# Will this change to a Trainium2 kernel pass its check?

The kernel runs 3 model parts in a row (gte, moonl, ernie) on the 8 cores of one Trainium2 chip. It is written with Tile and Bass and kept as a source tree under src/, which a build step joins into one file. The check builds it, runs it in the instruction-level simulator with the race detector on, and compares the outputs with a reference. The source before the change passes.

## The change

~~~diff
--- a/src/common/arena.py
+++ b/src/common/arena.py
@@ -3,16 +3,16 @@
 from src.common.base import BF, F32, P, nbytes
 BANK = 2048
 ZONES = {
-    "const": 11264,
+    "const": 12288,
     "early": 44608,
     "late": 17920,
     "mid": 43136,
     "cache": 33792,
     "act_a": 14080,
-    "act_b": 23040,
+    "act_b": 22016,
 }
 RINGS = {
-    "soft_p": (1280, 3), "soft_t": (1280, 3), "soft_stat": (32, 6), "ln_sq": (1024, 2), "ln_stat": (32, 4),
+    "soft_p": (1280, 3), "soft_t": (1280, 3), "soft_stat": (32, 6), "ln_sq": (1024, 2), "ln_stat": (64, 4),
     "rsqrt": (32, 4), "rope_t": (1536, 2), "rows32": (2048, 3), "rows16": (1024, 2), "ffn_act": (1024, 2), "moonl_kr": (256, 2),
 }
 def room(shape, dtype):
--- a/src/common/attend.py
+++ b/src/common/attend.py
@@ -1,6 +1,7 @@
 from dataclasses import dataclass
 from typing import Any
 from src.common.base import ACTF, ALU, AXIS, BF, F32, P
+from src.common.warm import warm
 @dataclass
 class Tile:
     q: Any
@@ -17,6 +18,8 @@
     pieces = 2 if t.n > 512 else 1
     w = t.n // pieces
     ps = k.arena.banks(t.kind, [P, 2 if t.kind == "pair" else 1, 512], F32)
+    if t.kind == "pair":
+        warm(k, ps[:, 0, :], 1)
     for i in range(pieces):
         k.pe.matmul(ps[0 : t.rows, i, 0:w], lhsT=t.q, rhs=t.kT[:, i * w : (i + 1) * w], start=True, stop=t.diagonal is None)
     if t.diagonal is not None:
--- a/src/common/consts.py
+++ b/src/common/consts.py
@@ -61,6 +61,7 @@
         self.s, self.not_s = self.parity[:, 0:1], self.parity[:, 1:2]
         self.minus_half = arena.sb("minus_half", [P, 1], F32, zone="const")
         self.ones = arena.sb("ones", [1, P], zone="const")
+        self.zeros = arena.sb("zeros", [P, 512], zone="const")
         self.first = (tile[:, 0 : 2 * P], shared[:, 0 : 2 * P])
         self.rest = [(tile[:, 2 * P :], shared[:, 2 * P :]), (ftile[:], f[:, :])]
         self.core = lambda pid: (ptile[:], per[ds(pid * P, P), :])
@@ -70,6 +71,7 @@
         k.dve.tensor_copy(self.s, bits[:])
         k.dve.tensor_scalar(out=self.not_s, in0=self.s, scalar1=-1.0, scalar2=1.0, op0=ALU.mult, op1=ALU.add)
     def fill(self, k):
+        k.dve.memset(self.zeros[:], 0.0)
         k.pool.memset(self.minus_half[:], -0.5)
         k.pool.memset(self.ones[:], 1.0)
 
--- a/src/common/ffn.py
+++ b/src/common/ffn.py
@@ -1,4 +1,5 @@
 from src.common.base import ALU, BF, F32, P
+from src.common.warm import warm
 def gated_down(k, name, wgu, wd, sizes, chunks, xT, f, func, dim, source):
     a, n, nb = k.arena, 8 * f, f // 16
     zone = f"act_{name[-1]}"
@@ -6,6 +7,8 @@
     at = 0
     for m, size in enumerate(sizes):
         ps = a.banks("pair", [P, 2, 512], F32)
+        if m == 0:
+            warm(k, ps[:, 0, :], 6)
         for i in range(2):
             view = ps[0:size, i, 0:n].rearrange("p (r t) -> p r t", r=8)
             for c in range(chunks):
--- a/src/common/norms.py
+++ b/src/common/norms.py
@@ -8,21 +8,22 @@
     k.pool.tensor_tensor(out=root, in0=var, in1=k.c.minus_half[0:rows, :], op=ALU.pow)
     return root
 def layer_norm(k, fold, ps, dim, eps, out):
-    a, n, w = k.arena, fold.rows, fold.width
-    x = a.ring("rows32", [P, 384], F32)[0:n, 0:w]
-    st = a.ring("ln_stat", [P, 3], F32)
-    total, neg, square = (st[0:n, i : i + 1] for i in range(3))
-    k.dve.tensor_scalar(out=x, in0=ps[0:n, 0:w], scalar1=1.0, scalar2=0.0, op0=ALU.mult, op1=ALU.add, accum_out=total)
+    a, n, w, count = k.arena, fold.rows, fold.width, fold.groups
+    st = a.ring("ln_stat", [P, 12], F32)
+    col = lambda i: st[0:n, i : i + 1]
+    k.dve.bn_stats(out=st[0:n, 0:6], in_=ps[0:n, 0:w])
+    k.dve.bn_aggr(out=st[0:n, 6:8], in_=st[0:n, 0:6])
     yield
-    sums = token_sums(k, fold, total)
-    k.dve.tensor_scalar(out=neg, in0=sums[0:n, :], scalar1=-1.0 / dim, scalar2=None, op0=ALU.mult)
-    sq = a.ring("ln_sq", [P, 512], BF)
-    k.act.activation(out=sq[0:n, 0:w], in_=x, func=ACTF.Square, bias=neg, accum_out=square)
+    sums = token_sums(k, fold, st[0:n, 6:8])
+    mean, off, square = col(8), col(9), col(10)
+    k.dve.tensor_scalar(out=mean, in0=sums[0:n, 0:1], scalar1=1.0 / count, scalar2=None, op0=ALU.mult)
+    k.dve.tensor_tensor(out=off, in0=col(6), in1=mean, op=ALU.subtract)
+    k.dve.scalar_tensor_tensor(out=square, in0=off, scalar=off, in1=col(7), op0=ALU.mult, op1=ALU.add)
     yield
     sums = token_sums(k, fold, square)
-    rstd = rsqrt(k, sums[0:n, :], 1.0 / dim, eps)
+    rstd = rsqrt(k, sums[0:n, :], 1.0 / count, eps)
     yield
-    k.dve.tensor_scalar(out=out, in0=x, scalar1=neg, scalar2=rstd, op0=ALU.add, op1=ALU.mult)
+    k.dve.tensor_scalar(out=out, in0=ps[0:n, 0:w], scalar1=mean, scalar2=rstd, op0=ALU.subtract, op1=ALU.mult)
 def rms_norm(k, fold, x, dim, eps, out):
     n, w = fold.rows, fold.width
     sq = k.arena.ring("ln_sq", [P, 512], BF)
--- a/src/common/out.py
+++ b/src/common/out.py
@@ -12,5 +12,5 @@
             for j in range(fold.groups):
                 lo = fold.stride * j + 16 * i + first
                 dst = out[row : row + 8 * m, fold.cols(j)].rearrange("(r a) c -> r a c", a=m)
-                k.stream.load(out=dst, in_=buf[:, lo : lo + m, :])
+                k.sp.dma_start(out=dst, in_=buf[:, lo : lo + m, :])
 
--- /dev/null
+++ b/src/common/warm.py
@@ -0,0 +1,5 @@
+from src.common.base import P
+def warm(k, ps, n):
+    for _ in range(n):
+        k.pe.matmul(ps[:, 0:512], lhsT=k.c.zeros[:, 0:P], rhs=k.c.zeros[:], start=True, stop=True)
+
--- a/src/gte/load.py
+++ b/src/gte/load.py
@@ -1,29 +1,32 @@
 from types import SimpleNamespace
-from src.common.base import ACTF, P
+from src.common.base import ACTF, P, ds
 from src.gte.config import HIDDEN, KC
 def begin(k):
-    a, sp, ins, c = k.arena, k.sp, k.ins, k.c
+    a, sp, pool, ins, c = k.arena, k.sp, k.pool, k.ins, k.c
     g = k.g = SimpleNamespace()
     g.x = a.sb("gte_x", [P, 5, 768], zone="early")
-    g.w3 = a.sb("gte_w3", [P, 3, KC, 192], zone="early")
+    g.w = a.sb("gte_w", [P, 3, KC, P], zone="early")
     g.brow = a.sb("gte_brow", [1, 3, 192], zone="early")
     g.cs = a.sb("gte_cs", [P, 2, 5, 32], zone="early")
     k.act.preload_act_table(ACTF.Exp)
-    sp.dma_start(out=c.first[0], in_=c.first[1])
+    k.act.dma_start(out=c.pid[:], in_=k.nc.partition_id_tensor[0:1, 0:1].broadcast_to([P, 1]))
     w = {n: ins[f"gte_w_{n}"][:, :].rearrange("(c p) n -> p c n", p=P) for n in "kqv"}
     x = ins["gte_x"][P:640, :].rearrange("(b p) n -> p b n", p=P)
+    shared = lambda i: sp.dma_start(out=g.w[:, i, :, 64:128], in_=w["kqv"[i]][:, :, 64:128])
+    sp.dma_start(out=c.first[0], in_=c.first[1])
     sp.dma_start(out=g.x[:, 0, :], in_=x[:, 0, :])
     sp.dma_start(out=g.x[:, 1:3, :], in_=x[:, 1:3, :])
-    sp.dma_start(out=g.w3[:, 0], in_=w["k"])
+    shared(0)
     sp.dma_start(out=g.x[:, 3, :], in_=x[:, 3, :])
     sp.dma_start(out=g.x[:, 4, :], in_=ins["gte_x"][0:P, :])
-    for i, n in ((1, "q"), (2, "v")):
-        sp.dma_start(out=g.w3[:, i], in_=w[n])
-    k.act.dma_start(out=c.pid[:], in_=k.nc.partition_id_tensor[0:1, 0:1].broadcast_to([P, 1]))
+    shared(1)
+    shared(2)
     for i, n in enumerate(("cos", "sin")):
-        k.act.dma_start(out=g.cs[:, i], in_=ins[f"gte_{n}"][:, :].rearrange("(b p) e -> p b e", p=P))
+        pool.dma_start(out=g.cs[:, i], in_=ins[f"gte_{n}"][:, :].rearrange("(b p) e -> p b e", p=P))
+    parity = pool.partition_id() % 2
     for i, n in enumerate("kqv"):
-        k.act.dma_start(out=g.brow[0:1, i, :], in_=ins[f"gte_b_{n}"][:].unsqueeze(0))
+        pool.dma_start(out=g.w[:, i, :, 0:64], in_=w[n][:, :, ds(parity * P, 64)])
+        pool.dma_start(out=g.brow[0:1, i, :], in_=ins[f"gte_b_{n}"][:].unsqueeze(0))
 def weights(k):
     a, ins, g, load = k.arena, k.ins, k.g, k.stream
     g.wo = a.sb("gte_wo", [P, 8, 768], zone="early")
@@ -43,7 +46,7 @@
 def release(k, stage):
     a = k.arena
     if stage == "attention":
-        a.free(*(f"gte_{n}" for n in ("xT", "w3", "brow", "cs", "cosT", "sinT", "kT", "qT", "qsh", "v", "bias", "bv")))
+        a.free(*(f"gte_{n}" for n in ("xT", "w", "brow", "cs", "cosT", "sinT", "kT", "qT", "qsh", "v", "bias", "bv")))
         a.drop_ring("gte_raw")
     elif stage == "mix":
         a.free("gte_x", "gte_wo")
--- a/src/gte/qkv.py
+++ b/src/gte/qkv.py
@@ -1,6 +1,7 @@
 from src.common.base import ACTF, ALU, BF, F32, P
 from src.common.consts import runs
 from src.common.rope import rotate
+from src.common.warm import warm
 from src.gte.config import KC
 def transpose_block(k, b):
     g = k.g
@@ -10,11 +11,6 @@
     cols = slice(b * P, (b + 1) * P)
     k.dve.tensor_copy(g.xT[:, 0:3, cols], pt[:, 0:3, :])
     k.act.copy(g.xT[:, 3:6, cols], pt[:, 3:6, :])
-def own_head(k, i):
-    g, c = k.g, k.c
-    own = g.w3[:, i, :, 0:64]
-    k.dve.tensor_scalar(out=own, in0=own, scalar1=c.not_s, scalar2=None, op0=ALU.mult)
-    k.dve.scalar_tensor_tensor(out=own, in0=g.w3[:, i, :, 128:192], scalar=c.s, in1=own, op0=ALU.mult, op1=ALU.add)
 def table(k, i, t):
     pt = k.arena.banks("one", [P, 5, P], BF)
     for b in range(5):
@@ -30,13 +26,18 @@
             col = slice(2 * j + i, 2 * j + i + 1)
             k.pe.matmul(ps[0:64, col], lhsT=g.brow[0:1, i, lo : lo + 64], rhs=c.ident[0:1, 0:1], start=True, stop=True)
             k.pe.matmul(ps[64:128, col], lhsT=g.brow[0:1, i, 64:128], rhs=c.ident[0:1, 0:1], start=True, stop=True)
-    k.dve.tensor_scalar(out=g.bias[:, 2:4], in0=ps[:, 0:2], scalar1=c.not_s, scalar2=None, op0=ALU.mult)
-    k.dve.scalar_tensor_tensor(out=g.bias[:, 0:2], in0=ps[:, 2:4], scalar=c.s, in1=g.bias[:, 2:4], op0=ALU.mult, op1=ALU.add)
-    k.dve.tensor_scalar(out=g.bias[:, 1:2], in0=g.bias[:, 1:2], scalar1=0.125, scalar2=None, op0=ALU.mult)
+    both = k.arena.ring("rsqrt", [P, 4], F32)
+    k.act.copy(both[:], ps[:])
+    pool = k.pool
+    pool.tensor_scalar(out=both[:, 0:2], in0=both[:, 0:2], scalar1=c.not_s, scalar2=None, op0=ALU.mult)
+    pool.tensor_scalar(out=both[:, 2:4], in0=both[:, 2:4], scalar1=c.s, scalar2=None, op0=ALU.mult)
+    pool.tensor_tensor(out=g.bias[:, 0:2], in0=both[:, 0:2], in1=both[:, 2:4], op=ALU.add)
+    pool.tensor_scalar(out=g.bias[:, 1:2], in0=g.bias[:, 1:2], scalar1=0.125, scalar2=None, op0=ALU.mult)
     row = g.brow[0:1, 2, :]
-    k.dve.tensor_scalar(out=g.bv[0:1, 64:128], in0=row[:, 0:64], scalar1=c.not_s[0:1], scalar2=None, op0=ALU.mult)
-    k.dve.scalar_tensor_tensor(out=g.bv[0:1, 0:64], in0=row[:, 128:192], scalar=c.s[0:1], in1=g.bv[0:1, 64:128], op0=ALU.mult, op1=ALU.add)
-    k.dve.tensor_copy(g.bv[0:1, 64:128], row[:, 64:128])
+    pool.tensor_scalar(out=row[:, 0:64], in0=row[:, 0:64], scalar1=c.not_s[0:1], scalar2=None, op0=ALU.mult)
+    pool.tensor_scalar(out=row[:, 128:192], in0=row[:, 128:192], scalar1=c.s[0:1], scalar2=None, op0=ALU.mult)
+    pool.tensor_tensor(out=g.bv[0:1, 0:64], in0=row[:, 0:64], in1=row[:, 128:192], op=ALU.add)
+    pool.tensor_copy(g.bv[0:1, 64:128], row[:, 64:128])
 def pieces(out, half):
     if half:
         return [(out[:, 320:640], slice(0, 320))]
@@ -53,17 +54,18 @@
     def product(i, h):
         ps = a.banks("pair", [P, 320], F32)
         for kc in range(KC):
-            k.pe.matmul(ps[:], lhsT=g.w3[:, i, kc, 0:P], rhs=g.xT[:, kc, 320 * h : 320 * h + 320], start=kc == 0, stop=kc == KC - 1)
+            k.pe.matmul(ps[:], lhsT=g.w[:, i, kc, :], rhs=g.xT[:, kc, 320 * h : 320 * h + 320], start=kc == 0, stop=kc == KC - 1)
         raws[i, h] = a.ring("gte_raw", [P, 320])
         k.act.activation(out=raws[i, h][:], in_=ps[:], func=ACTF.Identity, bias=g.bias[:, i : i + 1], scale=(1.0, 0.125)[i])
     def turned(i, h):
         out, cols = (g.kT, g.qT)[i], slice(320 * h, 320 * h + 320)
         rotate(k, pieces(out, h) if i else [(out[:, cols], slice(0, 320))], raws[i, h][:], g.cos[:, cols], g.sin[:, cols], c.swap_gte)
+    warm(k, a.banks("pair", [P, 512], F32), 8)
     transpose_block(k, 0)
     table(k, 0, g.cos)
+    warm(k, a.banks("pair", [P, 512], F32), 3)
     transpose_block(k, 1)
     biases(k)
-    own_head(k, 0)
     transpose_block(k, 2)
     table(k, 1, g.sin)
     product(0, 0)
@@ -71,16 +73,14 @@
     transpose_block(k, 4)
     turned(0, 0)
     product(0, 1)
-    own_head(k, 1)
     product(1, 0)
     turned(0, 1)
     product(1, 1)
-    own_head(k, 2)
     turned(1, 0)
     for b in range(5):
         ps = a.banks("one", [P, P], F32)
         for kc in range(KC):
-            k.pe.matmul(ps[:], lhsT=g.xT[:, kc, b * P : (b + 1) * P], rhs=g.w3[:, 2, kc, 0:P], start=kc == 0, stop=False)
+            k.pe.matmul(ps[:], lhsT=g.xT[:, kc, b * P : (b + 1) * P], rhs=g.w[:, 2, kc, :], start=kc == 0, stop=False)
         k.pe.matmul(ps[:], lhsT=c.ones[0:1, :], rhs=g.bv[0:1, :], start=False, stop=True)
         k.act.copy(g.v[:, b, :], ps[:])
         if b == 0:
--- a/src/moonl/mix.py
+++ b/src/moonl/mix.py
@@ -34,6 +34,6 @@
     gain = k.gain["moonl_g_m"].rearrange("p (j h) -> p j h", j=fold.groups).unsqueeze(3).broadcast_to([P, fold.groups, fold.blocks, T])
     k.dve.tensor_tensor(out=send[:].rearrange("p (j h) t -> p j h t", j=fold.groups), in0=pt, in1=gain, op=ALU.mult)
     there.gather(send[:].rearrange("p c t -> p (c t)"))
-    a.free(f"moonl_hT_{ch.name}", f"gte_y_{ch.name}")
+    a.free(f"moonl_hT_{ch.name}")
     return x, full
 
--- a/src/schedule.py
+++ b/src/schedule.py
@@ -22,15 +22,17 @@
 from src.moonl.config import CHUNKS as MOONL_CHUNKS
 A, B = CHUNKS
 MA, MB = MOONL_CHUNKS
-def together(*gens):
+def together(*gens, steps=None):
     results, live = [None] * len(gens), dict(enumerate(gens))
     while live:
         for i, gen in list(live.items()):
-            try:
-                next(gen)
-            except StopIteration as stop:
-                results[i] = stop.value
-                del live[i]
+            for _ in range(steps[i] if steps else 1):
+                try:
+                    next(gen)
+                except StopIteration as stop:
+                    results[i] = stop.value
+                    del live[i]
+                    break
     return results
 def finish(gen):
     return together(gen)[0]
@@ -97,42 +99,39 @@
         return (yield from attend(k, "moonl_a", rows_out, tiles, 1))
     mixed_a, sums_b = together(chain_a(), ffn_b)
     gte_load.release(k, "ffn")
-    bufs = [rows.send(k, "gte_a", A.fold, y_a)]
-    keys = ernie_keys.prepare(k)
-    some(keys, 6)
-    (mx_a, mh_a), y_b, _ = together(moonl_mix.chunk(k, MA, mixed_a, A.fold, y_a), gte_ffn.finish(k, B, x_b, sums_b), keys)
+    finish(ernie_keys.prepare(k))
+    (mx_a, mh_a), y_b = together(moonl_mix.chunk(k, MA, mixed_a, A.fold, y_a), gte_ffn.finish(k, B, x_b, sums_b))
     gte_load.release(k, "norms")
     full_b = finish(moonl_pre.chunk(k, MB, B.fold, y_b))
     sums_a = finish(moonl_ffn.chunk(k, MA, mh_a))
-    bufs.append(rows.send(k, "gte_b", B.fold, y_b))
+    bufs = [rows.send(k, f"gte_{ch.name}", ch.fold, y) for ch, y in ((A, y_a), (B, y_b))]
+    k.arena.free("gte_y_a")
     finish(moonl_qkv.chunk(k, MB, full_b))
     moonl_load.release(k, "qkv")
     rows_b, tiles_b = moonl_attention.chunk(k, MB)
-    some(tiles_b, 1)
+    some(tiles_b, 2)
     y1_a = moonl_ffn.finish(k, MA, mx_a, sums_a)
     ernie_qkv.gather_rows(k, y1_a)
     some(tiles_b, 2)
+    for ch, buf in zip(CHUNKS, bufs):
+        rows.store(k, ch.fold, buf, ch.blocks, lambda b: ROWS[b], k.outs[0])
+    project = ernie_qkv.project(k)
+    mixed_b, _ = together(attend(k, "moonl_b", rows_b, tiles_b, 3), project)
+    moonl_load.release(k, "attention")
+    buf_a = rows.send(k, "moonl_a", MA.fold, y1_a)
+    rows.store(k, MA.fold, buf_a, MA.blocks, lambda b: 128 * b, k.outs[1])
+    attention = ernie_attention.run(k)
+    some(attention, 2)
+    mx_b, mh_b = finish(moonl_mix.chunk(k, MB, mixed_b, B.fold, y_b))
     def tail():
-        yield from ernie_qkv.project(k)
-        yield from ernie_attention.run(k)
+        yield from attention
         yield from ernie_mix.project(k)
         yield from ernie_ffn.run(k)
     def chain_b():
-        mixed = yield from attend(k, "moonl_b", rows_b, tiles_b, 3)
-        moonl_load.release(k, "attention")
-        yield
-        yield
-        mx, mh = yield from moonl_mix.chunk(k, MB, mixed, B.fold, y_b, late=True)
-        yield
-        yield
-        sums = yield from moonl_ffn.chunk(k, MB, mh, late=True)
-        y = moonl_ffn.finish(k, MB, mx, sums)
-        return y, rows.send(k, "moonl_b", MB.fold, y)
-    buf_a = rows.send(k, "moonl_a", MA.fold, y1_a)
-    _, (y1_b, buf_b) = together(tail(), chain_b())
+        sums = yield from moonl_ffn.chunk(k, MB, mh_b, late=True)
+        y = moonl_ffn.finish(k, MB, mx_b, sums)
+        return rows.send(k, "moonl_b", MB.fold, y)
+    _, buf_b = together(tail(), chain_b(), steps=(1, 2))
     ernie_ffn.total(k)
-    for ch, buf in zip(CHUNKS, bufs):
-        rows.store(k, ch.fold, buf, ch.blocks, lambda b: ROWS[b], k.outs[0])
-    for ch, buf in zip(MOONL_CHUNKS, (buf_a, buf_b)):
-        rows.store(k, ch.fold, buf, ch.blocks, lambda b: 128 * b, k.outs[1])
+    rows.store(k, MB.fold, buf_b, MB.blocks, lambda b: 128 * b, k.outs[1])
 
~~~

## Review

The diff reshapes zones, norms, loads, bias code and the schedule. How does the arena place zones, rings and PSUM banks, and what does it check when const grows and act_b shrinks?

~~~text
$ cat -n src/common/arena.py | sed -n '1,72p'
1	from math import prod
2	import concourse.bass as bass
3	from src.common.base import BF, F32, P, nbytes
4	BANK = 2048
5	ZONES = {
6	    "const": 11264,
7	    "early": 44608,
8	    "late": 17920,
9	    "mid": 43136,
10	    "cache": 33792,
11	    "act_a": 14080,
12	    "act_b": 23040,
13	}
14	RINGS = {
15	    "soft_p": (1280, 3), "soft_t": (1280, 3), "soft_stat": (32, 6), "ln_sq": (1024, 2), "ln_stat": (32, 4),
16	    "rsqrt": (32, 4), "rope_t": (1536, 2), "rows32": (2048, 3), "rows16": (1024, 2), "ffn_act": (1024, 2), "moonl_kr": (256, 2),
17	}
18	def room(shape, dtype):
19	    return -(-prod(shape[1:]) * nbytes(dtype) // 32) * 32
20	class Arena:
21	    def __init__(self, tc, stack):
22	        self.sbuf = stack.enter_context(tc.tile_pool(name="sb", bufs=1))
23	        self.turns = stack.enter_context(tc.tile_pool(name="turns", bufs=1))
24	        self.psum = stack.enter_context(tc.tile_pool(name="ps", bufs=1, space=bass.MemoryType.PSUM))
25	        self.zones, at = {}, 0
26	        for name, size in ZONES.items():
27	            self.zones[name] = (at, at + size)
28	            at += size
29	        self.live, self.freed, self.count, self.rings = {}, [], 0, {}
30	    def _fit(self, name, size, zone):
31	        at, end = self.zones[zone]
32	        spots = []
33	        for lo, hi in sorted(v for v in self.live.values() if v[1] > at and v[0] < end) + [(end, end)]:
34	            if lo - at >= size:
35	                spots += [(at, lo - at), (lo - size, lo - at)]
36	            at = max(at, hi)
37	        assert spots, f"zone {zone} has no {size} bytes for {name}: {sorted((v, n) for n, v in self.live.items() if self.zones[zone][0] <= v[0] < end)}"
38	        age = lambda lo: max([i for i, (a, b) in enumerate(self.freed) if a < lo + size and b > lo], default=-1)
39	        return min(spots, key=lambda s: (max(0, age(s[0]) - len(self.freed) + 4), s[1], s[0]))[0]
40	    def sb(self, name, shape, dtype=BF, zone="act_a"):
41	        assert name not in self.live, name
42	        size = room(shape, dtype)
43	        lo = self._fit(name, size, zone)
44	        self.live[name] = (lo, lo + size)
45	        self.count += 1
46	        return self.sbuf.tile([P, *shape[1:]], dtype, name=f"{name}_{self.count}", tag=f"{name}_{self.count}", offset=lo)
47	    def free(self, *names):
48	        for name in names:
49	            self.freed.append(self.live.pop(name))
50	    def open_ring(self, name, size, n, zone="act_a"):
51	        lo = self._fit(name, size * n, zone)
52	        self.live[name], self.rings[name] = (lo, lo + size * n), [lo, size, n, 0]
53	    def drop_ring(self, *names):
54	        self.free(*names)
55	        for name in names:
56	            del self.rings[name]
57	    def ring(self, name, shape, dtype=BF):
58	        self.count += 1
59	        tag = f"{name}_{self.count}"
60	        if name in RINGS:
61	            size, n = RINGS[name]
62	            assert room(shape, dtype) <= size, name
63	            return self.turns.tile([P, *shape[1:]], dtype, name=tag, tag=name, bufs=n)
64	        lo, size, n, i = self.rings[name]
65	        assert room(shape, dtype) <= size, name
66	        self.rings[name][3] += 1
67	        return self.sbuf.tile([P, *shape[1:]], dtype, name=tag, tag=tag, offset=lo + size * (i % n))
68	    def banks(self, kind, shape, dtype=F32):
69	        n, bufs = {"pair": (2, 2), "one": (1, 4)}[kind]
70	        assert prod(shape[1:]) * nbytes(dtype) <= BANK * n, shape
71	        self.count += 1
72	        return self.psum.tile([P, *shape[1:]], dtype, name=f"{kind}_{self.count}", tag=kind, bufs=bufs)
~~~

src/schedule.py is the file whose order the change rewrites most. In which order are the first chunks and releases issued before the change?

~~~text
$ cat -n src/schedule.py | sed -n '1,80p'
1	from src.common import gains, heads
2	from src.common import out as rows
3	from src.ernie import attention as ernie_attention
4	from src.ernie import ffn as ernie_ffn
5	from src.ernie import keys as ernie_keys
6	from src.ernie import load as ernie_load
7	from src.ernie import mix as ernie_mix
8	from src.ernie import qkv as ernie_qkv
9	from src.gte import attention as gte_attention
10	from src.gte import ffn as gte_ffn
11	from src.gte import load as gte_load
12	from src.gte import mix as gte_mix
13	from src.gte import qkv as gte_qkv
14	from src.gte.config import CHUNKS, ROWS
15	from src.moonl import attention as moonl_attention
16	from src.moonl import ffn as moonl_ffn
17	from src.moonl import load as moonl_load
18	from src.moonl import mix as moonl_mix
19	from src.moonl import pre as moonl_pre
20	from src.moonl import qkv as moonl_qkv
21	from src.moonl import tables as moonl_tables
22	from src.moonl.config import CHUNKS as MOONL_CHUNKS
23	A, B = CHUNKS
24	MA, MB = MOONL_CHUNKS
25	def together(*gens):
26	    results, live = [None] * len(gens), dict(enumerate(gens))
27	    while live:
28	        for i, gen in list(live.items()):
29	            try:
30	                next(gen)
31	            except StopIteration as stop:
32	                results[i] = stop.value
33	                del live[i]
34	    return results
35	def finish(gen):
36	    return together(gen)[0]
37	def some(gen, n):
38	    for _ in range(n):
39	        next(gen, None)
40	def loads(k):
41	    gte_load.begin(k)
42	    for out, in_ in k.c.rest:
43	        k.sp.dma_start(out=out, in_=in_)
44	    core = k.c.core(k.pool.partition_id())
45	    k.pool.dma_start(out=core[0], in_=core[1])
46	    gains.load(k)
47	    moonl_load.small(k)
48	    ernie_load.small(k)
49	    gte_load.weights(k)
50	    moonl_load.first(k)
51	    ernie_load.keys(k)
52	    moonl_load.second(k)
53	    ernie_load.values(k)
54	def attend(k, name, rows_out, tiles, blocks):
55	    yield from tiles
56	    recv, there = heads.open_mixed(k, name, blocks, name[-1])
57	    there.scatter_rows(rows_out[:].rearrange("p b c -> p (b c)"))
58	    k.arena.free(name.replace("_", "_mix_"))
59	    return recv
60	def run(k):
61	    with k.tc.manual_schedule():
62	        body(k)
63	def body(k):
64	    k.c.fill(k)
65	    loads(k)
66	    gte_mix.operands(k)
67	    moonl_pre.operands(k)
68	    k.c.find_parity(k)
69	    gte_qkv.project(k)
70	    rows_a, tiles_a = gte_attention.chunk(k, A)
71	    mixed_a = finish(attend(k, "gte_a", rows_a, tiles_a, 1))
72	    rows_b, tiles_b = gte_attention.chunk(k, B)
73	    some(tiles_b, 3)
74	    gains.columns(k)
75	    (x_a, full_a), mixed_b = together(gte_mix.chunk(k, A, mixed_a, late=True), attend(k, "gte_b", rows_b, tiles_b, 4))
76	    gte_load.release(k, "attention")
77	    gte_ffn.gains(k)
78	    moonl_load.prepare(k)
79	    moonl_tables.build(k)
80	    sums_a = finish(gte_ffn.chunk(k, A, full_a))
~~~

arena.py lines 33 to 39 place tiles between live spans, with regard to what was freed lately, and lines 69 to 72 give two pair slots and four one slots; the rings turn over a fixed count (lines 63 and 67). Lines 1 to 80 of schedule.py showed only the first part of the order; in which order do the remaining releases, sends and stores come?

~~~text
$ cat -n src/schedule.py | sed -n '80,137p'
80	    sums_a = finish(gte_ffn.chunk(k, A, full_a))
81	    x_b, full_b = finish(gte_mix.chunk(k, B, mixed_b))
82	    gte_load.release(k, "mix")
83	    ernie_load.attention_weights(k)
84	    ernie_load.ffn_weights(k)
85	    y_a = finish(gte_ffn.finish(k, A, x_a, sums_a))
86	    ffn_b = gte_ffn.chunk(k, B, full_b, late=True)
87	    pre_a = moonl_pre.chunk(k, MA, A.fold, y_a)
88	    some(pre_a, 4)
89	    ernie_keys.operands(k)
90	    moonl_qkv.begin(k)
91	    def chain_a():
92	        full = yield from pre_a
93	        yield
94	        yield
95	        yield from moonl_qkv.chunk(k, MA, full)
96	        rows_out, tiles = moonl_attention.chunk(k, MA)
97	        return (yield from attend(k, "moonl_a", rows_out, tiles, 1))
98	    mixed_a, sums_b = together(chain_a(), ffn_b)
99	    gte_load.release(k, "ffn")
100	    bufs = [rows.send(k, "gte_a", A.fold, y_a)]
101	    keys = ernie_keys.prepare(k)
102	    some(keys, 6)
103	    (mx_a, mh_a), y_b, _ = together(moonl_mix.chunk(k, MA, mixed_a, A.fold, y_a), gte_ffn.finish(k, B, x_b, sums_b), keys)
104	    gte_load.release(k, "norms")
105	    full_b = finish(moonl_pre.chunk(k, MB, B.fold, y_b))
106	    sums_a = finish(moonl_ffn.chunk(k, MA, mh_a))
107	    bufs.append(rows.send(k, "gte_b", B.fold, y_b))
108	    finish(moonl_qkv.chunk(k, MB, full_b))
109	    moonl_load.release(k, "qkv")
110	    rows_b, tiles_b = moonl_attention.chunk(k, MB)
111	    some(tiles_b, 1)
112	    y1_a = moonl_ffn.finish(k, MA, mx_a, sums_a)
113	    ernie_qkv.gather_rows(k, y1_a)
114	    some(tiles_b, 2)
115	    def tail():
116	        yield from ernie_qkv.project(k)
117	        yield from ernie_attention.run(k)
118	        yield from ernie_mix.project(k)
119	        yield from ernie_ffn.run(k)
120	    def chain_b():
121	        mixed = yield from attend(k, "moonl_b", rows_b, tiles_b, 3)
122	        moonl_load.release(k, "attention")
123	        yield
124	        yield
125	        mx, mh = yield from moonl_mix.chunk(k, MB, mixed, B.fold, y_b, late=True)
126	        yield
127	        yield
128	        sums = yield from moonl_ffn.chunk(k, MB, mh, late=True)
129	        y = moonl_ffn.finish(k, MB, mx, sums)
130	        return y, rows.send(k, "moonl_b", MB.fold, y)
131	    buf_a = rows.send(k, "moonl_a", MA.fold, y1_a)
132	    _, (y1_b, buf_b) = together(tail(), chain_b())
133	    ernie_ffn.total(k)
134	    for ch, buf in zip(CHUNKS, bufs):
135	        rows.store(k, ch.fold, buf, ch.blocks, lambda b: ROWS[b], k.outs[0])
136	    for ch, buf in zip(MOONL_CHUNKS, (buf_a, buf_b)):
137	        rows.store(k, ch.fold, buf, ch.blocks, lambda b: 128 * b, k.outs[1])
~~~

In norms.py, which tiles and columns does the old layer_norm hold over its yields, and what does it take from token_sums?

~~~text
$ cat -n src/common/norms.py | sed -n '1,35p'
1	from src.common.base import ACTF, ALU, BF, F32, P
2	from src.common.fold import token_sums
3	def rsqrt(k, mean, scale, eps):
4	    rows = mean.shape[0]
5	    st = k.arena.ring("rsqrt", [P, 2], F32)
6	    var, root = st[0:rows, 0:1], st[0:rows, 1:2]
7	    k.dve.tensor_scalar(out=var, in0=mean, scalar1=scale, scalar2=eps, op0=ALU.mult, op1=ALU.add)
8	    k.pool.tensor_tensor(out=root, in0=var, in1=k.c.minus_half[0:rows, :], op=ALU.pow)
9	    return root
10	def layer_norm(k, fold, ps, dim, eps, out):
11	    a, n, w = k.arena, fold.rows, fold.width
12	    x = a.ring("rows32", [P, 384], F32)[0:n, 0:w]
13	    st = a.ring("ln_stat", [P, 3], F32)
14	    total, neg, square = (st[0:n, i : i + 1] for i in range(3))
15	    k.dve.tensor_scalar(out=x, in0=ps[0:n, 0:w], scalar1=1.0, scalar2=0.0, op0=ALU.mult, op1=ALU.add, accum_out=total)
16	    yield
17	    sums = token_sums(k, fold, total)
18	    k.dve.tensor_scalar(out=neg, in0=sums[0:n, :], scalar1=-1.0 / dim, scalar2=None, op0=ALU.mult)
19	    sq = a.ring("ln_sq", [P, 512], BF)
20	    k.act.activation(out=sq[0:n, 0:w], in_=x, func=ACTF.Square, bias=neg, accum_out=square)
21	    yield
22	    sums = token_sums(k, fold, square)
23	    rstd = rsqrt(k, sums[0:n, :], 1.0 / dim, eps)
24	    yield
25	    k.dve.tensor_scalar(out=out, in0=x, scalar1=neg, scalar2=rstd, op0=ALU.add, op1=ALU.mult)
26	def rms_norm(k, fold, x, dim, eps, out):
27	    n, w = fold.rows, fold.width
28	    sq = k.arena.ring("ln_sq", [P, 512], BF)
29	    square = k.arena.ring("ln_stat", [P, 1], F32)
30	    k.act.activation(out=sq[0:n, 0:w], in_=x, func=ACTF.Square, accum_out=square[0:n, :])
31	    yield
32	    sums = token_sums(k, fold, square[0:n, :])
33	    rstd = rsqrt(k, sums[0:n, :], 1.0 / dim, eps)
34	    yield
35	    k.dve.tensor_scalar(out=out, in0=x, scalar1=rstd, scalar2=None, op0=ALU.mult)
~~~

The prints showed layer_norm yielding at lines 16, 21 and 24 of norms.py. In mix.py of gte, how is ps taken and what runs around layer_norm?

~~~text
$ cat -n src/gte/mix.py | sed -n '1,35p'
1	from src.common import heads
2	from src.common.base import ALU, F32, P
3	from src.common.exchange import Exchange
4	from src.common.fold import by_chunk, linear_steps, transposed
5	from src.common.norms import layer_norm
6	from src.gte.config import CHUNKS, D, EPS, KC
7	def operands(k):
8	    k.g.mixT = {}
9	    for ch in CHUNKS:
10	        t = k.g.mixT[ch.name] = k.arena.sb(f"mixT_{ch.name}", [P, 8, ch.fold.stride], zone="const")
11	        k.pool.memset(t[:], 0.0)
12	def chunk(k, ch, recv, late=False):
13	    a, g, c = k.arena, k.g, k.c
14	    fold, n, w, f = ch.fold, ch.fold.rows, ch.fold.width, ch.tokens
15	    full = a.sb(f"gte_x1T_all_{ch.name}", [P, 8, KC * f], zone=f"act_{ch.name}")
16	    there = Exchange(k, full[:], ch.name, late)
17	    mixT = g.mixT[ch.name]
18	    heads.turn(k, f"gte_{ch.name}", recv, mixT)
19	    yield
20	    ps = a.banks("one", [P, w], F32)
21	    steps = [(c.sel[b], lambda j, b=b: g.x[:, b, fold.cols(j)]) for b in ch.blocks]
22	    steps += [(mixT[:, r, :], lambda j, r=r: g.wo[:, r, fold.cols(j)]) for r in range(8)]
23	    yield from linear_steps(k, fold, ps, steps)
24	    n16 = a.ring("rows16", [P, 384])
25	    yield from layer_norm(k, fold, ps, D, EPS, n16[0:n, 0:w])
26	    pt = by_chunk(fold, transposed(k, fold, n16), f)
27	    yield
28	    own = a.sb(f"gte_x1T_{ch.name}", [P, KC, f], zone="act_a")
29	    shape = [P, fold.groups, fold.blocks, f]
30	    tmp = a.ring("rows32", [P, 384], F32)[:, 0 : KC * f].rearrange("p (j h t) -> p j h t", j=fold.groups, h=fold.blocks)
31	    gain, bias = (k.gain[v].rearrange("p (j h) -> p j h", j=fold.groups).unsqueeze(3).broadcast_to(shape) for v in ("gte_g_a", "gte_b_a"))
32	    k.dve.tensor_tensor(out=tmp, in0=pt, in1=gain, op=ALU.mult)
33	    k.dve.tensor_tensor(out=own[:].rearrange("p (j h) t -> p j h t", j=fold.groups), in0=tmp, in1=bias, op=ALU.add)
34	    there.gather(own[:].rearrange("p c t -> p (c t)"))
35	    return own, full
~~~

What does token_sums in fold.py allocate, and how do fold groups, widths and strides enter the sums on which the equal weights of the new mean rest?

~~~text
$ cat -n src/common/fold.py | sed -n '1,39p'
1	from dataclasses import dataclass
2	from src.common.base import BF, F32, P
3	@dataclass(frozen=True)
4	class Fold:
5	    groups: int
6	    stride: int
7	    width: int
8	    @property
9	    def rows(self):
10	        return self.groups * self.stride
11	    @property
12	    def blocks(self):
13	        return self.width // P
14	    def cols(self, j):
15	        return slice(self.width * j, self.width * (j + 1))
16	    def part(self, j, n=None):
17	        return slice(self.stride * j, self.stride * j + (n or self.stride))
18	def linear(k, fold, ps, steps, first=True, last=True):
19	    n = len(steps)
20	    for i, (lhsT, rhs) in enumerate(steps):
21	        for j in range(fold.groups):
22	            k.pe.matmul(ps[fold.part(j, lhsT.shape[-1]), 0 : fold.width], lhsT=lhsT, rhs=rhs(j),
23	                        start=first and i == 0, stop=last and i == n - 1)
24	def linear_steps(k, fold, ps, steps, first=True, last=True):
25	    for i in range(0, len(steps), 3):
26	        linear(k, fold, ps, steps[i : i + 3], first and i == 0, last and i + 3 >= len(steps))
27	        yield
28	def transposed(k, fold, src):
29	    pt = k.arena.banks("one", [P, fold.blocks, P], BF)
30	    for h in range(fold.blocks):
31	        k.pe.transpose(pt[:, h, 0 : fold.rows], src[0 : fold.rows, h * P : (h + 1) * P], k.c.ident[0 : fold.rows, 0 : fold.rows])
32	    return pt
33	def by_chunk(fold, pt, tokens):
34	    return pt[:, :, 0 : fold.rows].rearrange("p h (j t) -> p j h t", j=fold.groups)[:, :, :, 0:tokens]
35	def token_sums(k, fold, stats):
36	    n = stats.shape[-1]
37	    ps = k.arena.banks("one", [P, n], F32)
38	    k.pe.matmul(ps[0 : fold.rows, :], lhsT=k.c.rows[fold.stride][0 : fold.rows, 0 : fold.rows], rhs=stats, start=True, stop=True)
39	    return ps
~~~

In attend.py, how many banks does each tile step hold over a yield, while a PSUM tile of layer_norm is now held too?

~~~text
$ cat -n src/common/attend.py | sed -n '1,64p'
1	from dataclasses import dataclass
2	from typing import Any
3	from src.common.base import ACTF, ALU, AXIS, BF, F32, P
4	@dataclass
5	class Tile:
6	    q: Any
7	    kT: Any
8	    n: int
9	    v: Any
10	    place: Any
11	    diagonal: Any = None
12	    kind: str = "pair"
13	    @property
14	    def rows(self):
15	        return self.q.shape[-1]
16	def scores(k, t):
17	    pieces = 2 if t.n > 512 else 1
18	    w = t.n // pieces
19	    ps = k.arena.banks(t.kind, [P, 2 if t.kind == "pair" else 1, 512], F32)
20	    for i in range(pieces):
21	        k.pe.matmul(ps[0 : t.rows, i, 0:w], lhsT=t.q, rhs=t.kT[:, i * w : (i + 1) * w], start=True, stop=t.diagonal is None)
22	    if t.diagonal is not None:
23	        k.pe.matmul(ps[0 : t.rows, 0, t.n - P : t.n], lhsT=k.c.ident[:, 0 : t.rows], rhs=t.diagonal, start=False, stop=True)
24	    t.s = ps[0 : t.rows, 0:pieces, 0:w]
25	def maxima(k, t):
26	    t.stat = k.arena.ring("soft_stat", [P, 3], F32)
27	    k.dve.tensor_reduce(out=t.stat[0 : t.rows, 0:1], in_=t.s, axis=AXIS.XY, op=ALU.max, negate=True)
28	def exponentials(k, t):
29	    t.p = k.arena.ring("soft_p", [P, 640], BF)
30	    view = t.p[0 : t.rows, 0 : t.n].rearrange("p (i w) -> p i w", i=t.s.shape[1])
31	    k.act.activation(out=view, in_=t.s, func=ACTF.Exp, bias=t.stat[0 : t.rows, 0:1], scale=1.0, accum_out=t.stat[0 : t.rows, 1:2])
32	def flip(k, tiles, i):
33	    t, nb = tiles[i], tiles[i].n // P
34	    pt = k.arena.banks("one", [P, nb, P], BF)
35	    for b in range(nb):
36	        k.pe.transpose(pt[:, b, 0 : t.rows], t.p[0 : t.rows, b * P : (b + 1) * P], k.c.ident[0 : t.rows, 0 : t.rows])
37	    t.pT = k.arena.ring("soft_t", [P, 5, P], BF)
38	    if i + 1 < len(tiles):
39	        exponentials(k, tiles[i + 1])
40	    if i + 2 < len(tiles):
41	        maxima(k, tiles[i + 2])
42	    (k.act.copy if i % 2 else k.dve.tensor_copy)(t.pT[:, 0:nb, 0 : t.rows], pt[:, :, 0 : t.rows])
43	def mix(k, t):
44	    nb = t.n // P
45	    out = k.arena.banks("one", [P, 64], F32)
46	    for b in range(nb):
47	        k.pe.matmul(out[0 : t.rows, :], lhsT=t.pT[:, b, 0 : t.rows], rhs=t.v(b), start=b == 0, stop=b == nb - 1)
48	    inv = t.stat[0 : t.rows, 2:3]
49	    k.dve.reciprocal(out=inv, in_=t.stat[0 : t.rows, 1:2])
50	    t.place(out[0 : t.rows, :], inv)
51	def run(k, tiles):
52	    n = len(tiles)
53	    for t in tiles[0:2]:
54	        scores(k, t)
55	        maxima(k, t)
56	    exponentials(k, tiles[0])
57	    for i in range(n):
58	        if i + 2 < n:
59	            scores(k, tiles[i + 2])
60	        flip(k, tiles, i)
61	        if i:
62	            mix(k, tiles[i - 1])
63	        yield
64	    mix(k, tiles[-1])
~~~

The prints gave norms.py line 17 and 22 token sums in one banks, attend.py lines 34 and 45 two more one banks per step, and mix.py line 20 a ps now read after the last yield. Next the zones: which sb, open_ring, free and drop_ring lines fill and empty them under src/moonl?

~~~text
$ grep -rnE '\bsb\(|open_ring|\bfree\(|drop_ring\(' src/moonl
src/moonl/mix.py:19:    full = a.sb(f"moonl_hT_all_{ch.name}", [P, 8, 8 * T], zone=f"act_{ch.name}")
src/moonl/mix.py:27:    x = a.sb(f"moonl_x_{ch.name}", [P, w], F32, zone=f"act_{ch.name}")
src/moonl/mix.py:33:    send = a.sb(f"moonl_hT_{ch.name}", [P, 8, T], zone=f"act_{ch.name}")
src/moonl/mix.py:37:    a.free(f"moonl_hT_{ch.name}", f"gte_y_{ch.name}")
src/moonl/pre.py:46:        t = k.m.pre[ch.name] = k.arena.sb(f"moonl_pre_{ch.name}", [P, NC, ch.tokens], zone="const")
src/moonl/pre.py:50:    full = a.sb(f"moonl_full_{ch.name}", [P, 8, NC * T], zone=f"act_{ch.name}")
src/moonl/tables.py:6:    wide = a.sb("moonl_cs_wide", [P, 4, 2, 2, 16])
src/moonl/tables.py:27:    a.free("moonl_cs_wide", "moonl_cs")
src/moonl/attention.py:6:    send = a.sb(f"moonl_mix_{ch.name}", [P, len(ch.blocks), P], zone=f"act_{ch.name}")
src/moonl/ffn.py:7:    recv = a.sb(f"moonl_sums_{ch.name}", [P, len(ch.blocks) * D], zone=f"act_{ch.name}")
src/moonl/ffn.py:12:    a.free(f"moonl_{ch.name}_part")
src/moonl/ffn.py:17:    y = a.sb(f"moonl_y_{ch.name}", [P, ch.fold.width], zone=f"act_{ch.name}")
src/moonl/ffn.py:19:    a.free(f"moonl_x_{ch.name}", f"moonl_sums_{ch.name}")
src/moonl/load.py:7:    m.cs = a.sb("moonl_cs", [P, 4, 32])
src/moonl/load.py:12:    m.wkv_raw, m.wq_raw = a.sb("moonl_wkv_raw", [P, 8, 288], zone="act_b"), a.sb("moonl_wq_raw", [P, 8, 192], zone="act_b")
src/moonl/load.py:13:    m.lift = a.sb("moonl_lift", [P, 2, 256], zone="mid")
src/moonl/load.py:14:    m.cos, m.sin = a.sb("moonl_cosT", [P, 512], zone="mid"), a.sb("moonl_sinT", [P, 512], zone="mid")
src/moonl/load.py:15:    m.own = {ch.name: a.sb(f"moonl_own_{ch.name}", [ch.tokens, 4, 16], F32, zone="mid") for ch in CHUNKS}
src/moonl/load.py:20:    m.wo = a.sb("moonl_wo", [P, 8, 1024], zone="mid")
src/moonl/load.py:22:    m.wgu = a.sb("moonl_wgu", [P, 2, 8, HIDDEN], zone="mid")
src/moonl/load.py:25:    m.wd = a.sb("moonl_wd", [P, 3, 1024], zone="mid")
src/moonl/load.py:32:    m.wkv, m.wq = a.sb("moonl_wkv", [P, KC, 288], zone="mid"), a.sb("moonl_wq", [P, KC, 192], zone="mid")
src/moonl/load.py:42:    a.free("moonl_wkv_raw", "moonl_wq_raw")
src/moonl/load.py:45:        k.arena.free("moonl_wkv", "moonl_wq", "moonl_lift", "moonl_cosT", "moonl_sinT", "moonl_own_a", "moonl_own_b")
src/moonl/load.py:47:        k.arena.free("moonl_qT", "moonl_kT", "moonl_v")
src/moonl/load.py:49:        k.arena.free("moonl_wo")
src/moonl/qkv.py:6:    m.qT, m.kT = a.sb("moonl_qT", [P, HEADS, 512]), a.sb("moonl_kT", [P, HEADS, 512])
src/moonl/qkv.py:7:    m.v = a.sb("moonl_v", [P, 4, P])
src/moonl/qkv.py:14:    lat = a.sb(f"moonl_latT_{ch.name}", [P, 2, n], zone=f"act_{ch.name}")
src/moonl/qkv.py:40:    a.free(f"moonl_full_{ch.name}", f"moonl_latT_{ch.name}")
~~~

Which tiles stand in common/ffn.py, in which zone, and when are they freed?

~~~text
$ cat -n src/common/ffn.py | sed -n '1,44p'
1	from src.common.base import ALU, BF, F32, P
2	def gated_down(k, name, wgu, wd, sizes, chunks, xT, f, func, dim, source):
3	    a, n, nb = k.arena, 8 * f, f // 16
4	    zone = f"act_{name[-1]}"
5	    hid = a.sb(f"{name}_hid", [P, len(sizes), nb, P], zone=zone)
6	    at = 0
7	    for m, size in enumerate(sizes):
8	        ps = a.banks("pair", [P, 2, 512], F32)
9	        for i in range(2):
10	            view = ps[0:size, i, 0:n].rearrange("p (r t) -> p r t", r=8)
11	            for c in range(chunks):
12	                k.pe.matmul(view, lhsT=wgu[:, i, c, at : at + size], rhs=xT(c), start=c == 0, stop=c == chunks - 1)
13	                if c == chunks // 2 - 1:
14	                    yield
15	            if i == 0:
16	                act = a.ring("ffn_act", [P, 512])
17	                k.act.activation(out=act[0:size, 0:n], in_=ps[0:size, 0, 0:n], func=func)
18	            yield
19	        out = hid[0:size, m].rearrange("p i (r a) -> p r i a", r=8)
20	        pair = [x[0:size, 0:n].rearrange("p (r i a) -> p r i a", r=8, a=16) for x in (act, ps[:, 1])]
21	        k.dve.tensor_tensor(out=out, in0=pair[0], in1=pair[1], op=ALU.mult)
22	        at += size
23	    a.free(source)
24	    part, half = a.sb(f"{name}_part", [P, nb, dim], zone=zone), dim // 2
25	    for i in range(nb):
26	        ps = a.banks("pair", [P, 2, 512], F32)
27	        for h in range(2):
28	            for m, size in enumerate(sizes):
29	                k.pe.matmul(ps[:, h, 0:half], lhsT=hid[0:size, m, i, :], rhs=wd[0:size, m, h * half : (h + 1) * half],
30	                            start=m == 0, stop=m == len(sizes) - 1)
31	        k.act.copy(part[:, i, 0:half], ps[:, 0, 0:half])
32	        k.dve.tensor_copy(part[:, i, half:dim], ps[:, 1, 0:half])
33	        yield
34	    a.free(f"{name}_hid")
35	    return part
36	def reduce_rows(k, fold, recv, blocks, dim, last=True):
37	    ps = k.arena.banks("one", [P, fold.width], F32)
38	    m = fold.stride
39	    for i in range(blocks):
40	        lhsT = k.c.sumw[:, 64 - 16 * i : 64 - 16 * i + m]
41	        for j in range(fold.groups):
42	            at = i * dim + fold.width * j
43	            k.pe.matmul(ps[fold.part(j), :], lhsT=lhsT, rhs=recv[:, at : at + fold.width], start=i == 0, stop=last and i == blocks - 1)
44	    return ps
~~~

How does exchange.py use semaphores, which the reordered sends depend on?

~~~text
$ cat -n src/common/exchange.py | sed -n '1,24p'
1	from contextlib import ExitStack
2	from src.common.base import GROUPS
3	class Exchange:
4	    def __init__(self, k, out, stream, late=False):
5	        self.k, self.out, self.stream, self.stack = k, out, stream, ExitStack()
6	        late or self._open()
7	    def _open(self):
8	        self.cc = self.stack.enter_context(self.k.tc.collective(replica_groups=GROUPS, shared_outs=[self.out], sems=1, stream=self.stream))
9	    def _send(self, pairs, **pattern):
10	        hasattr(self, "cc") or self._open()
11	        (recv,) = self.cc.sems
12	        inc = sum(self.cc.remote_dma_broadcast_einops(out, in_, remote_sem=recv, **pattern) for out, in_ in pairs)
13	        self.cc.wait_inc(recv, inc, acquire=[self.out])
14	        self.stack.close()
15	    def gather_rows(self, pairs):
16	        self._send(pairs, repeat="R p f -> S (R p) f")
17	    def scatter_columns(self, in_):
18	        self._send([(self.out, in_)], rearrange="R p S f -> S p R f")
19	    def gather(self, in_):
20	        self._send([(self.out, in_)], repeat="R p f -> S p R f")
21	    def gather_dram(self, in_):
22	        self._send([(self.out, in_)], repeat="R p f -> S R p f")
23	    def scatter_rows(self, in_):
24	        self._send([(self.out, in_)], rearrange="R (S a) f -> S (R a) f")
~~~

Which blocks, widths and hidden sizes do the config files set, on which the bytes of act_b and the fold counts rest?

~~~text
$ grep -rnE '=.*(Fold\(|Chunk\(|^[A-Z])|^(HIDDEN|KC|NC|T|D|HEADS|EPS|CHUNKS|ROWS|KEYS|UNITS|SEQS|A|B)\b|zone=f|sizes|\(P, P|layer_norm|gated_down' src
src/gte/mix.py:5:from src.common.norms import layer_norm
src/gte/mix.py:15:    full = a.sb(f"gte_x1T_all_{ch.name}", [P, 8, KC * f], zone=f"act_{ch.name}")
src/gte/mix.py:25:    yield from layer_norm(k, fold, ps, D, EPS, n16[0:n, 0:w])
src/gte/config.py:3:D, KC, EPS = 768, 6, 1e-5
src/gte/config.py:4:HIDDEN = 384
src/gte/config.py:5:ROWS = [128, 256, 384, 512, 0]
src/gte/config.py:14:CHUNKS = (Chunk("a", (0,), Fold(3, 32, 256)), Chunk("b", (1, 2, 3, 4), Fold(2, 64, 384)))
src/gte/attention.py:5:    send = a.sb(f"gte_mix_{ch.name}", [P, len(ch.blocks), P], zone=f"act_{ch.name}")
src/gte/ffn.py:3:from src.common.ffn import gated_down, reduce_rows
src/gte/ffn.py:4:from src.common.norms import layer_norm
src/gte/ffn.py:21:    recv = a.sb(f"gte_sums_{ch.name}", [P, nb * D], zone=f"act_{ch.name}")
src/gte/ffn.py:24:    part = yield from gated_down(k, f"gte_{ch.name}", g.wgu, g.wd, (P, P, P), KC, lambda c: xT[:, :, c, :], f, ACTF.Gelu_apprx_tanh, D, f"gte_x1T_all_{ch.name}")
src/gte/ffn.py:37:    yield from layer_norm(k, fold, ps, D, EPS, x)
src/gte/ffn.py:38:    y = a.sb(f"gte_y_{ch.name}", [P, w], zone=f"act_{ch.name}")
src/ernie/config.py:2:D, EPS = 1024, 1e-6
src/ernie/config.py:4:SEQS = 3
src/ernie/config.py:6:UNITS = 2 * SEQS
src/ernie/config.py:7:KEYS, NB = 1408, 11
src/ernie/config.py:8:HIDDEN = 384
src/ernie/config.py:9:FOLD = Fold(4, 32, 256)
src/moonl/mix.py:19:    full = a.sb(f"moonl_hT_all_{ch.name}", [P, 8, 8 * T], zone=f"act_{ch.name}")
src/moonl/mix.py:27:    x = a.sb(f"moonl_x_{ch.name}", [P, w], F32, zone=f"act_{ch.name}")
src/moonl/mix.py:33:    send = a.sb(f"moonl_hT_{ch.name}", [P, 8, T], zone=f"act_{ch.name}")
src/moonl/pre.py:50:    full = a.sb(f"moonl_full_{ch.name}", [P, 8, NC * T], zone=f"act_{ch.name}")
src/moonl/config.py:3:D, KC, EPS = 1024, 6, 1e-6
src/moonl/config.py:5:HEADS = 2
src/moonl/config.py:6:HIDDEN = 352
src/moonl/config.py:8:NC = 9
src/moonl/config.py:20:CHUNKS = (Chunk("a", (0,), Fold(4, 32, 256)), Chunk("b", (1, 2, 3), Fold(2, 64, 512)))
src/moonl/attention.py:6:    send = a.sb(f"moonl_mix_{ch.name}", [P, len(ch.blocks), P], zone=f"act_{ch.name}")
src/moonl/ffn.py:3:from src.common.ffn import gated_down, reduce_rows
src/moonl/ffn.py:7:    recv = a.sb(f"moonl_sums_{ch.name}", [P, len(ch.blocks) * D], zone=f"act_{ch.name}")
src/moonl/ffn.py:10:    part = yield from gated_down(k, f"moonl_{ch.name}", m.wgu, m.wd, SIZES, 8, lambda c: xT[:, :, c, :], ch.tokens, ACTF.Silu, D, f"moonl_hT_all_{ch.name}")
src/moonl/ffn.py:17:    y = a.sb(f"moonl_y_{ch.name}", [P, ch.fold.width], zone=f"act_{ch.name}")
src/moonl/qkv.py:14:    lat = a.sb(f"moonl_latT_{ch.name}", [P, 2, n], zone=f"act_{ch.name}")
src/schedule.py:23:A, B = CHUNKS
src/common/ffn.py:2:def gated_down(k, name, wgu, wd, sizes, chunks, xT, f, func, dim, source):
src/common/ffn.py:5:    hid = a.sb(f"{name}_hid", [P, len(sizes), nb, P], zone=zone)
src/common/ffn.py:7:    for m, size in enumerate(sizes):
src/common/ffn.py:28:            for m, size in enumerate(sizes):
(43 lines in all)
~~~

Which rows and tiles do the rotating ring callers in src take by name, so that their true sizes and the growth by ln_stat can be weighed, and which kind do the Tile callers give?

~~~text
$ grep -rnE '\.ring\("|Exchange\(|kind=|Tile\(' src
src/gte/mix.py:16:    there = Exchange(k, full[:], ch.name, late)
src/gte/mix.py:24:    n16 = a.ring("rows16", [P, 384])
src/gte/mix.py:30:    tmp = a.ring("rows32", [P, 384], F32)[:, 0 : KC * f].rearrange("p (j h t) -> p j h t", j=fold.groups, h=fold.blocks)
src/gte/attention.py:18:        return Tile(q, g.kT[part, :], 640, lambda b: g.v[:, b, part], place)
src/gte/ffn.py:22:    there = Exchange(k, recv[:], ch.name, late)
src/gte/ffn.py:36:    x = a.ring("rows32", [P, 384], F32)[0:n, 0:w]
src/gte/qkv.py:57:        raws[i, h] = a.ring("gte_raw", [P, 320])
src/ernie/mix.py:9:    there = Exchange(k, heads[:], "a", True)
src/ernie/mix.py:12:    there = Exchange(k, terms[:], "a", True)
src/ernie/attention.py:15:    g.stat = a.ring("ernie_stat", [P, 7], F32)
src/ernie/attention.py:16:    g.p = a.ring("ernie_p", [P, KEYS + 2])
src/ernie/attention.py:28:    g.pT = k.arena.ring("ernie_pT", [P, NB, P])
src/ernie/attention.py:41:    both, mix = a.ring("ernie_both", [P, P], F32), a.ring("ernie_mix", [P, P])
src/ernie/ffn.py:8:    there = Exchange(k, every[:], "a", True)
src/ernie/qkv.py:7:    there = Exchange(k, k.e.x3[:], "a")
src/ernie/qkv.py:10:    h = k.arena.ring("rows16", [P, 256], BF)
src/ernie/qkv.py:21:    there = Exchange(k, rows[0:TOKENS, :], "a", True)
src/moonl/mix.py:20:    there = Exchange(k, full[:], ch.name, late)
src/moonl/mix.py:29:    h = a.ring("rows16", [P, w])
src/moonl/pre.py:8:    sq = a.ring("ln_sq", [P, 512])
src/moonl/pre.py:9:    sums = a.ring("ln_stat", [P, 2], F32)
src/moonl/pre.py:19:    out = a.ring("rows16", [P, 384])
src/moonl/pre.py:28:    sq = a.ring("ln_sq", [P, 512])
src/moonl/pre.py:29:    sums = a.ring("ln_stat", [P, 1], F32)
src/moonl/pre.py:32:    row = a.ring("rows16", [P, 288])
src/moonl/pre.py:34:    t = a.ring("moonl_kr", [P, 2, 2, 16], F32)
src/moonl/pre.py:51:    there = Exchange(k, full[:], ch.name, late)
src/moonl/attention.py:11:        return Tile(m.qT[0:96, h, P * b : P * b + P], m.kT[0:96, h, :], P * (b + 1), lambda kb: m.v[:, kb, part], place, c.mask if b else c.mask0,
src/moonl/ffn.py:8:    there = Exchange(k, recv[:], ch.name, late)
src/common/consts.py:68:        bits = k.arena.ring("rsqrt", [P, 1], U32)
src/common/rope.py:8:    t = k.arena.ring("rope_t", [P, 2, 384])
src/common/ffn.py:16:                act = a.ring("ffn_act", [P, 512])
src/common/attend.py:26:    t.stat = k.arena.ring("soft_stat", [P, 3], F32)
src/common/attend.py:29:    t.p = k.arena.ring("soft_p", [P, 640], BF)
src/common/attend.py:37:    t.pT = k.arena.ring("soft_t", [P, 5, P], BF)
src/common/heads.py:5:    return recv, Exchange(k, recv[:].rearrange("p b c -> p (b c)"), name[-1])
src/common/out.py:6:    Exchange(k, buf[:, :, :], name).gather_dram(y[0 : fold.rows, :])
src/common/norms.py:5:    st = k.arena.ring("rsqrt", [P, 2], F32)
src/common/norms.py:12:    x = a.ring("rows32", [P, 384], F32)[0:n, 0:w]
src/common/norms.py:13:    st = a.ring("ln_stat", [P, 3], F32)
(43 lines in all)
~~~

The ring lines showed rows32 asked for 384 F32 columns and ln_stat, before the change, for 3; the diff now asks for 12. The range of modulo, the moonl mix body and the true SBUF limit stay unread. Does the changed kernel come through the check?

## Verdict

1. The change makes layer_norm read ps in PSUM after its last yield, selects own weights by a dynamic DMA, adds zeros and warm matmuls, moves stores and reorders the end.
2. Banks: beside gte attention, the scores have kind pair (gte/attention.py line 18 gives no kind). No cycle was found.
3. Statistics: folds have equal widths of 256 or 384 and three or two groups. The mean of group means, and the mean of variance plus squared offset, are exact.
4. Memory: zeros takes 1024 bytes and const gains 12288 - 11264 = 1024. The fit of act_a and the total SBUF room were not fully worked through and are open.
5. Values: parity times 128 picks columns 0 or 128, as own_head did. The range of modulo is open. The products that select the bias are by 0 or 1, in SBUF before the pool engine reads them.
6. Lifetimes: gte_y_a is freed after both its send and mix; gte_y_b stays. Stores wait through acquire in exchange.py line 13.
7. The heaviest risk, the held ps, likely does not fire.

Forecast: passes.

## The check

~~~text
tile_stack_gte_moonl_ernie.py: 37 modules, 1489 lines
Relative error of output 0 in the simulator: 4.521e-03
Relative error of output 1 in the simulator: 7.813e-03
Relative error of output 2 in the simulator: 9.392e-03
1 passed
~~~

## What the pass rests on

The changed kernel passed, with errors of 4.521e-03, 7.813e-03 and 9.392e-03. gte finish of chunk b now holds its ps over three yields beside moonl mix of chunk a. At which step does moonl mix take its own ps, and how many yields keep it?

~~~text
$ cat -n src/moonl/mix.py | sed -n '12,38p'
12	            n = min(fold.width - at, old.width - col, 768 - (fold.width * j + at) % 768)
13	            lhsT = k.c.ident[0 : old.rows, old.part(src)]
14	            k.pe.matmul(ps[fold.part(j), at : at + n], lhsT=lhsT, rhs=y[0 : old.rows, col : col + n], start=False, stop=at + n == fold.width)
15	            at += n
16	def chunk(k, ch, recv, old, y, late=False):
17	    a, m, T = k.arena, k.m, ch.tokens
18	    fold, w = ch.fold, ch.fold.width
19	    full = a.sb(f"moonl_hT_all_{ch.name}", [P, 8, 8 * T], zone=f"act_{ch.name}")
20	    there = Exchange(k, full[:], ch.name, late)
21	    mixT = k.g.mixT[ch.name]
22	    heads.turn(k, f"moonl_{ch.name}", recv, mixT)
23	    yield
24	    ps = a.banks("one", [P, w], F32)
25	    yield from linear_steps(k, fold, ps, [(mixT[:, r, :], lambda j, r=r: m.wo[:, r, fold.cols(j)]) for r in range(8)], last=False)
26	    residual(k, fold, ps, old, y)
27	    x = a.sb(f"moonl_x_{ch.name}", [P, w], F32, zone=f"act_{ch.name}")
28	    k.dve.tensor_copy(x[:], ps[:])
29	    h = a.ring("rows16", [P, w])
30	    yield from rms_norm(k, fold, x[:], D, EPS, h[:])
31	    pt = by_chunk(fold, transposed(k, fold, h), T)
32	    yield
33	    send = a.sb(f"moonl_hT_{ch.name}", [P, 8, T], zone=f"act_{ch.name}")
34	    gain = k.gain["moonl_g_m"].rearrange("p (j h) -> p j h", j=fold.groups).unsqueeze(3).broadcast_to([P, fold.groups, fold.blocks, T])
35	    k.dve.tensor_tensor(out=send[:].rearrange("p (j h) t -> p j h t", j=fold.groups), in0=pt, in1=gain, op=ALU.mult)
36	    there.gather(send[:].rearrange("p c t -> p (c t)"))
37	    a.free(f"moonl_hT_{ch.name}")
38	    return x, full
~~~

The lines showed that moonl mix takes ps at line 24, after one yield, and copies it out at line 28 after the linear steps. gte finish holds its own ps over those linear steps. Does the build still find an order when the one kind has two slots?

The four slots of kind one in arena.py line 69 let layer_norm keep ps until its last tensor_scalar. In schedule.py, moonl_mix.chunk of a and gte_ffn.finish of b run together. After their first yields the mix takes ps, then layer_norm asks token_sums for a third bank. With two slots this third bank waits for either ps: one is freed after the later matmuls of the same tensor engine, the other after a vector read that needs these sums. The build should likely stop with a cycle of slot waits.

~~~diff
--- a/src/common/arena.py
+++ b/src/common/arena.py
@@ -66,7 +66,7 @@
         self.rings[name][3] += 1
         return self.sbuf.tile([P, *shape[1:]], dtype, name=tag, tag=tag, offset=lo + size * (i % n))
     def banks(self, kind, shape, dtype=F32):
-        n, bufs = {"pair": (2, 2), "one": (1, 4)}[kind]
+        n, bufs = {"pair": (2, 2), "one": (1, 2)}[kind]
         assert prod(shape[1:]) * nbytes(dtype) <= BANK * n, shape
         self.count += 1
         return self.psum.tile([P, *shape[1:]], dtype, name=f"{kind}_{self.count}", tag=kind, bufs=bufs)
~~~

A deadlock at the build is likely, reported by Tile's scheduler as tile slots waiting for each other, with a token_sums matmul or its bank of kind one named on the tensor engine; no core should run.

~~~text
tile_stack_gte_moonl_ernie.py: 37 modules, 1489 lines
E   concourse.bass_interp.DeadlockException: Deadlock detected!
E   Tile one_266_1361 (needed by I-1362, InstMatmult from src/common/fold.py:38) is waiting for a slot of tag 'one' of pool 'ps' (bufs=2); all of that tag's slots are held by one_262_1329, one_265_1348.
E   If the tiles on a line above must be live at the same time, raise bufs= for their tag or give some of them another tag.
Core 0 deadlocked waiting for tile slot one_266_1361 (space=PSUM, bytes=262144, tag=Some("one_ps_101")) in I-1362
(cores stuck: [0]; every core's waits and its program are in check.log)
1 failed
~~~

## Why

The changed layer_norm in src/common/norms.py reads ps after its last yield, so this PSUM tile of kind one stays live across both token_sums calls, each of which takes another. With four slots in src/common/arena.py the check passed. With two, the build stopped: tile one_266_1361, needed by the matmul at src/common/fold.py:38, waited while one_262_1329 and one_265_1348 held both slots. The message does not name the holders' call sites; they are likely the ps of gte_ffn.finish and moonl_mix.chunk. Neither three slots nor the old source with two was run, so the runs do not isolate the longer hold. The pattern: with four slots of kind one the kernel passed before and after the change, and with two the changed kernel deadlocked at the build.

Read before the verdict: src/common/arena.py:1-72, src/schedule.py:1-80, src/schedule.py:80-137, src/common/norms.py:1-35, src/gte/mix.py:1-35, src/common/fold.py:1-39, src/common/attend.py:1-64, src/common/ffn.py:1-44, src/common/exchange.py:1-24.
